# Will this change to a Trainium2 kernel pass its check?

The kernel runs 3 model parts in a row (pe, gru, lumina) on the 8 cores of one Trainium2 chip. It is written with Tile and Bass and kept as a source tree under src/, which a build step joins into one file. The check builds it, runs it in the instruction-level simulator with the race detector on, and compares the outputs with a reference. The source before the change passes.

## The change

~~~diff
--- a/src/gru/layer.py
+++ b/src/gru/layer.py
@@ -6,7 +6,7 @@
     up, (first, second) = k.up_done, load.input_weights(k)
     groups = (([first], k.wo_done, 1), ([second], up[0], 1), (load.recurrent_weights(k), up[3], 1), (between, up[7], 12), (load.output_weights(k), up[7], 1))
     for items, mark, chunks in groups:
-        k.stream.each(items, 3, chunks, [(k.pe, mark), (k.dve, k.x2_moved)])
+        k.stream.each(items, 4, chunks, [(k.pe, mark), (k.pool, k.x2_moved)])
 def small_loads(k, free):
     batch = Batch(k.tc, "gru_small")
     for line, mark in free:
--- a/src/pe/layer.py
+++ b/src/pe/layer.py
@@ -40,7 +40,7 @@
         k.pool.after(k.dve, projected.turns[2, 0].raw)
         k.sp.after(k.pool, k.pool.mark(nc.gpsimd.memset(sb.pe_xo[:, 1], 0.0)))
         load.own_rows(k, loads.own)
-        k.stream.each(down[:6], 3, 2)
+        k.stream.each(down, 3, 2)
     projected.late[2] = load_behind_projections
     def after_maxes():
         own.append(output.Own(k, loads.own, s.wide.read[s.wide.count - 1]))
@@ -57,11 +57,10 @@
     attention.run(k, projected, s, after_maxes, read)
     (own, first_tokens), read = own, read[0]
     k.x.off(k.sp, "mix2")
-    k.stream.each(down[6:], 2, 2)
     k.stream.each(down_last, 2, 8, [(k.pe, k.mod)])
-    h2, parts = output.run(k, s, own.mark, first_tokens, lambda i, ready: mlp.first_part(k, i, ready))
+    h2, parts = output.run(k, s, own.mark, first_tokens, lambda i, ready: mlp.first_part(k, i, ready), lambda mark, cols: mlp.move_residual(k, mark, cols))
     mod.send(k, read, [h2])
-    act, x2_mark = mlp.up(k, h2, parts)
+    act = mlp.up(k, h2, parts)
     tables.use(k, tables.GATES)
     for line in (k.act, k.dve):
         k.x.departed(line, k.x.so_far())
@@ -71,6 +70,6 @@
     k.gains = mod.gains(k)
     entry = gru_layer.Entry(k, gru_layer.small_loads(k, [(k.pe, k.up_done[0])]))
     angles = lumina_layer.Angles(k)
-    y = mlp.down(k, act, x2_mark, entry.chunk)
+    y = mlp.down(k, act, entry.chunk)
     return y, entry, angles
 
--- a/src/pe/mlp.py
+++ b/src/pe/mlp.py
@@ -43,10 +43,11 @@
             take_early()
         if j % 4 == 3:
             k.up_done[j // 4] = k.pe.n
-    bias = sb.v_bdls[:, :].unsqueeze(2).broadcast_to([P, KC, OWN])
-    k.dve.after(*ready)
-    k.x2_moved = k.dve.mark(nc.vector.tensor_tensor(out=sb.pe_x2[:, :, :], in0=sb.pe_x2e[:, :, :], in1=bias, op=ALU.add))
-    return act, k.x2_moved
+    return act
+def move_residual(k, mark, cols):
+    k.pool.after(k.dve, mark)
+    bias = k.sb.v_bdls[:, :].unsqueeze(2).broadcast_to([P, KC, cols.stop - cols.start])
+    k.x2_moved = k.pool.mark(k.nc.gpsimd.tensor_add(k.sb.pe_x2[:, :, cols], k.sb.pe_x2e[:, :, cols], bias))
 def output_chunk(k, y, m, ps, mark):
     k.dve.after(k.pe, mark)
     y[m] = k.dve.mark(
@@ -54,10 +55,10 @@
             out=k.sb.pe_y0[:, m], in0=ps, scalar=vectors.col(k, "pe_ls_m", m), in1=k.sb.pe_x2[:, m], op0=ALU.mult, op1=ALU.add
         )
     )
-def down(k, act, x2_mark, follow):
+def down(k, act, follow):
     nc, sb = k.nc, k.sb
     y = {}
-    k.dve.after(k.dve, x2_mark)
+    k.dve.after(k.pool, k.x2_moved)
     for m in range(NOW):
         ps = sb.bank(BANKS_DOWN[m % 4])[:, 0:OWN]
         k.pe.after(k.act, act[HC // 2])
--- a/src/pe/output.py
+++ b/src/pe/output.py
@@ -61,17 +61,19 @@
         self.norm.root()
     def finish(self):
         return self.k.dve, self.norm.finish(self.h2, vectors.col(self.k, "pe_b_m", 0, KC))
-def run(k, s, x_mark, first, part):
+def run(k, s, x_mark, first, part, move):
     second, third, parts = Tokens(k, 1, k.act), Tokens(k, 2, k.act), []
     scores = s.score_ring.read[s.score_ring.count - 1]
     ready = first.finish()
     second.products(free=[(k.dve, first.mark)])
     second.residual(x_mark)
     parts.append(part(0, (ready, scores)))
+    move(second.mark, slice(0, second.cols.stop))
     second.sums()
     third.products(free=[scores])
     k.wo_done = third.projected
     third.residual(x_mark)
+    move(third.mark, third.cols)
     parts.append(part(1, ()))
     second.root()
     for pair in s.kept[LAST]:
~~~

## Review

The change moves the residual-plus-bias add from the vector engine to the pool engine, splits it by token columns, and merges the two down-weight streams into one earlier call. The first question is how src/pe/layer.py orders the loads, the attention and the output stage.

~~~text
$ cat -n src/pe/layer.py | sed -n '1,80p'
1	from src.common import consts, tables, vectors
2	from src.common.lines import Batch
3	from src.gru import layer as gru_layer
4	from src.lumina import layer as lumina_layer
5	from src.lumina import load as lumina_load
6	from src.lumina import mod
7	from src.pe import attention, first, load, mlp, output
8	from src.pe.config import TILES
9	class Loads:
10	    def __init__(self, k):
11	        tc = k.tc
12	        self.early, self.late, self.consts, self.qkv = (Batch(tc, n) for n in ("early", "late", "consts", "qkv"))
13	        self.angles, self.own = Batch(tc, "angles"), Batch(tc, "own")
14	        self.x = [Batch(tc, f"x{t}") for t in range(TILES)]
15	def start(k):
16	    loads = Loads(k)
17	    load.x_and_weights(k, loads.x, loads.qkv)
18	    consts.load(k, loads.consts)
19	    tables.use(k, tables.GATES)
20	    vectors.load_early(k, loads.early)
21	    load.angles(k, loads.angles)
22	    k.pid = k.nc.partition_id()
23	    for key, out, in_ in lumina_load.mod_weights(k):
24	        k.stream.push(key, out, in_)
25	    vectors.load_late(k, loads.late)
26	    return loads
27	def run(k):
28	    nc, sb = k.nc, k.sb
29	    loads = start(k)
30	    loads.x[TILES - 1].done(k.sp)
31	    down, down_last = load.down_weights(k)
32	    for key, out, in_ in (*load.output_weights(k), *load.up_weights(k)):
33	        k.stream.push(key, out, in_)
34	    projected, s = first.run(k, loads)
35	    own, read = [], []
36	    def load_behind_projections():
37	        k.sp.after(k.pe, projected.last)
38	        k.sp.after(k.pe, projected.turns[2, 0].turned)
39	        k.sp.after(k.dve, projected.turns[2, 0].raw)
40	        k.pool.after(k.dve, projected.turns[2, 0].raw)
41	        k.sp.after(k.pool, k.pool.mark(nc.gpsimd.memset(sb.pe_xo[:, 1], 0.0)))
42	        load.own_rows(k, loads.own)
43	        k.stream.each(down[:6], 3, 2)
44	    projected.late[2] = load_behind_projections
45	    def after_maxes():
46	        own.append(output.Own(k, loads.own, s.wide.read[s.wide.count - 1]))
47	        t, free = output.Tokens(k, 0, k.dve), [s.narrow.read[s.narrow.count - 1]]
48	        own.append(t)
49	        products = [lambda m=m: t.products(range(m, m + 2), free) for m in range(0, 8, 2)]
50	        none = lambda: None
51	        return [*own[0].calls(), *products, lambda: t.residual(own[0].mark), none, none, t.sums, none, none, t.root]
52	    def columns(*blocks):
53	        k.mod = mod.columns(k, projected.silu, blocks)
54	    for i in range(5):
55	        projected.beside[i] = lambda i=i: columns(*range(2 * i, min(2 * i + 2, 9)))
56	    projected.beside[5] = lambda: read.append(mod.keep(k, k.mod))
57	    attention.run(k, projected, s, after_maxes, read)
58	    (own, first_tokens), read = own, read[0]
59	    k.x.off(k.sp, "mix2")
60	    k.stream.each(down[6:], 2, 2)
61	    k.stream.each(down_last, 2, 8, [(k.pe, k.mod)])
62	    h2, parts = output.run(k, s, own.mark, first_tokens, lambda i, ready: mlp.first_part(k, i, ready))
63	    mod.send(k, read, [h2])
64	    act, x2_mark = mlp.up(k, h2, parts)
65	    tables.use(k, tables.GATES)
66	    for line in (k.act, k.dve):
67	        k.x.departed(line, k.x.so_far())
68	        k.x.off(line, "mix2")
69	    gru_layer.prefetch(k, lumina_load.projection_weights(k))
70	    lumina_layer.prefetch_early(k)
71	    k.gains = mod.gains(k)
72	    entry = gru_layer.Entry(k, gru_layer.small_loads(k, [(k.pe, k.up_done[0])]))
73	    angles = lumina_layer.Angles(k)
74	    y = mlp.down(k, act, x2_mark, entry.chunk)
75	    return y, entry, angles
~~~

The question is which engine writes pe_x2e in src/pe/output.py, and which mark is handed to the caller for each group of token columns.

~~~text
$ cat -n src/pe/output.py | sed -n '1,80p'
1	from src.common import banks, consts, norm, tables, vectors
2	from src.common.names import ALU, P
3	from src.pe.attention import LAST
4	from src.pe.config import CHUNKS, EPS, FIRST, KC, OWN, WIDTH
5	BANKS_OWN = banks.of("own")
6	class Own:
7	    def __init__(self, k, batch, free):
8	        self.k = k
9	        batch.done(k.pe)
10	        k.pe.after(*free)
11	    def calls(self):
12	        return [lambda i=i: self.quarter(i) for i in range(4)]
13	    def quarter(self, i):
14	        k, nc, sb, half = self.k, self.k.nc, self.k.sb, i // 2
15	        ps = sb.bank_bf(BANKS_OWN[half])[:, 0 : 4 * OWN].rearrange("p (k t) -> p k t", k=4)
16	        for c in (2 * i, 2 * i + 1):
17	            nc.tensor.transpose(ps[:, c % 4, 0:P], sb.pe_xo[:, 0, c * P : (c + 1) * P], sb.k_ident[:, :])
18	            inst = nc.tensor.transpose(ps[:, c % 4, P:OWN], sb.pe_xo[:, 1, c * P : (c + 1) * P], sb.k_ident[:, 0:32])
19	        if i % 2:
20	            k.dve.after(k.pe, k.pe.mark(inst))
21	            k.dve.after(k.pool, k.cols)
22	            rows = slice(4 * half, 4 * half + 4)
23	            bias = sb.v_bols[:, rows].unsqueeze(2).broadcast_to([P, 4, OWN])
24	            self.mark = k.dve.mark(nc.vector.tensor_tensor(out=sb.pe_x2e[:, rows], in0=ps, in1=bias, op=ALU.add))
25	class Tokens:
26	    def __init__(self, k, j, line):
27	        sb, (_, _, _, _, n, at) = k.sb, CHUNKS[j]
28	        self.k, self.j, self.line, self.cols = k, j, line, slice(at, at + n)
29	        self.bank = sb.bank(banks.of(f"wo{j}"))[:, 0 : KC * n].rearrange("p (m t) -> p m t", t=n)
30	        self.x = sb.pe_x2e[:, :, self.cols]
31	        if j == 0:
32	            self.c, self.xb, sq, rs, self.h2 = sb.pe_c0[:, :, :], sb.pe_x2b0[:, :, :], sb.pe_sq0[:, :, :], sb.pe_rs0[:, :, :], sb.pe_h2a[:, :, :]
33	        else:
34	            c, late = (sb.pe_c, sb.pe_cb)[j - 1], slice(at - FIRST, at - FIRST + n)
35	            self.c, self.xb, sq, rs, self.h2 = c[:, :, :], sb.pe_x2b[:, :, late], sb.pe_sq[:, :, late], sb.pe_rstd[:, :, late], sb.pe_h2[:, :, late]
36	        self.norm = norm.Stepwise(k, line, self.x, self.xb, self.c, sq, rs, WIDTH, consts.eps(k, EPS), banks.of(f"norm{j}"))
37	    def products(self, chunks=range(KC), free=()):
38	        k, sb = self.k, self.k.sb
39	        k.x.arrived(k.pe, f"mix{self.j}")
40	        for i in range(2):
41	            k.stream.wait(k.pe, f"w_o{i}")
42	        for pair in free:
43	            k.pe.after(*pair)
44	        for m in chunks:
45	            for r in range(KC):
46	                w = sb.w_o[:, r, m * P : (m + 1) * P]
47	                inst = k.nc.tensor.matmul(self.bank[:, m], lhsT=w, rhs=sb.pe_mixall[:, r, self.cols], start=m + r == 0, stop=r == KC - 1, skip_group_check=True)
48	        if KC - 1 in chunks:
49	            self.projected = k.pe.mark(inst)
50	    def residual(self, x_mark):
51	        k, nc = self.k, self.k.nc
52	        k.dve.after(k.pe, self.projected)
53	        k.dve.after(k.dve, x_mark)
54	        k.dve.chain(nc.vector.tensor_mul(self.c, self.bank, self.norm.wide(vectors.col(k, "pe_ls_a", 0, KC))))
55	        self.mark = k.dve.mark(nc.vector.tensor_add(self.x, self.c, self.x))
56	        self.line.after(k.dve, self.mark)
57	        self.rounded = self.line, self.line.mark((nc.scalar.copy if self.line is k.act else nc.vector.tensor_copy)(self.xb, self.x))
58	    def sums(self):
59	        self.norm.sums(self.mark, self.rounded, vectors.col(self.k, "pe_g_m", 0, KC))
60	    def root(self):
61	        self.norm.root()
62	    def finish(self):
63	        return self.k.dve, self.norm.finish(self.h2, vectors.col(self.k, "pe_b_m", 0, KC))
64	def run(k, s, x_mark, first, part):
65	    second, third, parts = Tokens(k, 1, k.act), Tokens(k, 2, k.act), []
66	    scores = s.score_ring.read[s.score_ring.count - 1]
67	    ready = first.finish()
68	    second.products(free=[(k.dve, first.mark)])
69	    second.residual(x_mark)
70	    parts.append(part(0, (ready, scores)))
71	    second.sums()
72	    third.products(free=[scores])
73	    k.wo_done = third.projected
74	    third.residual(x_mark)
75	    parts.append(part(1, ()))
76	    second.root()
77	    for pair in s.kept[LAST]:
78	        k.pe.after(*pair)
79	    third.sums()
80	    second.finish()
~~~

The question is where the tiles pe_x2 and pe_x2e are placed, which lines use them, and where the stream object and x2_moved are defined and used.

~~~text
$ grep -rnE 'pe_x2|x2_moved|stream\b|class Stream' src
src/main.py:6:from src.common.stream import Stream
src/main.py:17:        self.stream, self.x = Stream(tc, self.sp), Exchange(tc, nc)
src/main.py:19:        self.gains = self.x2_moved = 0
src/pe/output.py:24:            self.mark = k.dve.mark(nc.vector.tensor_tensor(out=sb.pe_x2e[:, rows], in0=ps, in1=bias, op=ALU.add))
src/pe/output.py:30:        self.x = sb.pe_x2e[:, :, self.cols]
src/pe/output.py:32:            self.c, self.xb, sq, rs, self.h2 = sb.pe_c0[:, :, :], sb.pe_x2b0[:, :, :], sb.pe_sq0[:, :, :], sb.pe_rs0[:, :, :], sb.pe_h2a[:, :, :]
src/pe/output.py:35:            self.c, self.xb, sq, rs, self.h2 = c[:, :, :], sb.pe_x2b[:, :, late], sb.pe_sq[:, :, late], sb.pe_rstd[:, :, late], sb.pe_h2[:, :, late]
src/pe/output.py:41:            k.stream.wait(k.pe, f"w_o{i}")
src/pe/layer.py:24:        k.stream.push(key, out, in_)
src/pe/layer.py:33:        k.stream.push(key, out, in_)
src/pe/layer.py:43:        k.stream.each(down[:6], 3, 2)
src/pe/layer.py:60:    k.stream.each(down[6:], 2, 2)
src/pe/layer.py:61:    k.stream.each(down_last, 2, 8, [(k.pe, k.mod)])
src/pe/mlp.py:12:        k.stream.wait(k.pe, f"w_up{j // 4}")
src/pe/mlp.py:48:    k.x2_moved = k.dve.mark(nc.vector.tensor_tensor(out=sb.pe_x2[:, :, :], in0=sb.pe_x2e[:, :, :], in1=bias, op=ALU.add))
src/pe/mlp.py:49:    return act, k.x2_moved
src/pe/mlp.py:54:            out=k.sb.pe_y0[:, m], in0=ps, scalar=vectors.col(k, "pe_ls_m", m), in1=k.sb.pe_x2[:, m], op0=ALU.mult, op1=ALU.add
src/pe/mlp.py:69:                    k.stream.wait(k.pe, f"w_dn{j // 4}")
src/pe/mlp.py:77:    k.stream.wait(k.pe, "w_dn_last")
src/pe/plan.py:36:    ("pe_x2e", W_QKV, (P, 8, 160), F32, "att", "up"),
src/pe/plan.py:37:    ("pe_x2", A0, (P, 8, 160), F32, "up", "l_wo"),
src/pe/plan.py:39:    ("pe_x2b0", A0 + 27328, (P, 8, FIRST), BF, "att", "att"),
src/pe/plan.py:43:    ("pe_x2b", A0 + 5120, (P, 8, 96), BF, "wo", "wo"),
src/gru/output.py:18:            k.stream.wait(k.pe, f"g_w_o{i}")
src/gru/layer.py:9:        k.stream.each(items, 3, chunks, [(k.pe, mark), (k.dve, k.x2_moved)])
src/gru/steps.py:38:        k.stream.wait(k.pe, f"g_w_back{i}")
src/gru/steps.py:68:        k.stream.wait(k.pe, f"g_w_in{i}")
src/common/stream.py:2:class Stream:
src/lumina/output.py:11:        k.stream.wait(k.pe, f"l_w_o{i}")
src/lumina/layer.py:4:        k.stream.push(key, out, in_, [(k.pe, k.up_done[7])])
src/lumina/layer.py:7:        k.stream.pieces(key, pieces, [(k.pe, k.down_done)], 4)
src/lumina/mlp.py:12:        k.stream.wait(k.pe, key)
src/lumina/mlp.py:49:    k.stream.wait(k.pe, "l_down")
src/lumina/plan.py:74:MIDDLE_USE = ("k_mats", "k_eps", "v_cols", "w_dn_last", "pe_hid", "pe_x2", "pe_y0", "pe_y0n", "g_yT", "g_y1", "l_mod", "l_g2", "l_recv", "l_x2", "l_xT", "l_x2b", "l_c", "l_sq2", "l_rstd", "l_h2", "l_h2all", "l_rsall", "l_w_gate", "l_w_up", "l_sh2", "l_bgu")
src/lumina/mod.py:21:        k.stream.wait(k.pe, f"l_mod{i}")
src/lumina/fold.py:13:            self.k.stream.wait(line, f"l_qkv{i}")
~~~

The grep showed pe_x2 at A0 from phase up in src/pe/plan.py line 37. Hazards: early write of pe_x2 over wo or att tiles; earlier w_dn loads over live tiles; stream depth 4 against its semaphores; gru loads over pe_x2e after a pool wait; reader ordering. The question is which tiles share these bytes and phases.

~~~text
$ cat -n src/pe/plan.py | sed -n '1,80p'
1	from src.common.names import BF, F32, P
2	from src.pe.config import FIRST
3	W_QKV, W_O, W_UP, W_DN, A0 = 4096, 10240, 26624, 92160, 157696
4	X_TILES = W_DN + 45056
5	DN_COLS = 6 * P
6	ROWS = (
7	    ("w_qkv", W_QKV, (P, 3, 8, P), BF, "start", "qkv"),
8	    ("w_o", W_O, (P, 8, 1024), BF, "start", "wo"),
9	    ("w_up", W_UP, (P, 8, 8, 512), BF, "start", "up"),
10	    ("w_dn_last", W_DN, (P, 32, 2 * P), BF, "att", "l_wo"),
11	    ("w_dn", W_DN + 16384, (P, 32, DN_COLS), BF, "att", "down"),
12	    ("pe_x", X_TILES, (P, 10, 1024), BF, "start", "qkv"),
13	    ("pe_hT", A0, (P, 8, 1280), BF, "start", "qkv"),
14	    ("pe_hn", W_DN + 32768, (P, 4, 1024), BF, "start", "qkv"),
15	    ("pe_qb", A0 + 20736, (P, 2, 2, 512), BF, "start", "qkv"),
16	    ("pe_t1", A0 + 26624, (P, 2, 512), BF, "start", "qkv"),
17	    ("pe_t2", W_DN + 40960, (P, 2, 512), BF, "start", "qkv"),
18	    ("pe_cvb", A0 + 28672, (P, P), F32, "start", "qkv"),
19	    ("pe_qa", A0 + 29184, (P, 2, 1280), BF, "start", "att"),
20	    ("pe_ka", A0 + 34304, (P, 2, 1280), BF, "start", "att"),
21	    ("pe_va", A0 + 39424, (P, 10, 2, 66), BF, "start", "att"),
22	    ("pe_cosT", A0 + 44544, (P, 1280), BF, "start", "qkv"),
23	    ("pe_sinT", A0 + 47104, (P, 1280), BF, "start", "qkv"),
24	    ("pe_mixall", A0 + 49664, (P, 8, 160), BF, "start", "wo"),
25	    ("v_bqkv", A0 + 53504, (1, 3, P), BF, "start", "qkv"),
26	    ("pe_angn", A0 + 52224, (P, 2, 10, 32), BF, "start", "qkv"),
27	    ("pe_angx", W_DN + 43008, (P, 8, 2, 32, 2), BF, "start", "qkv"),
28	    ("pe_PT0", A0, (P, 10, 512), BF, "att", "att"),
29	    ("pe_PT1", A0 + 10240, (P, 10, 512), BF, "att", "att"),
30	    ("pe_m2", A0 + 20480, (P, 2, 4, 2), F32, "att", "att"),
31	    ("pe_m1", A0 + 20608, (P, 2, 4), BF, "att", "att"),
32	    ("pe_mixt", A0 + 20672, (P, 4, P), BF, "att", "att"),
33	    ("pe_rl", A0 + 21696, (P, 2, 4), F32, "att", "att"),
34	    ("pe_mix", A0 + 24768, (P, 8, 160), BF, "att", "wo"),
35	    ("pe_xo", A0 + 44544, (P, 2, 1024), BF, "att", "att"),
36	    ("pe_x2e", W_QKV, (P, 8, 160), F32, "att", "up"),
37	    ("pe_x2", A0, (P, 8, 160), F32, "up", "l_wo"),
38	    ("pe_c0", A0 + 21728, (P, 8, FIRST), F32, "att", "wo"),
39	    ("pe_x2b0", A0 + 27328, (P, 8, FIRST), BF, "att", "att"),
40	    ("pe_sq0", A0 + 42080, (P, 8, FIRST), BF, "att", "wo"),
41	    ("pe_h2a", A0 + 43104, (P, 8, FIRST), BF, "att", "wo"),
42	    ("pe_rs0", A0 + 52224, (P, 2, FIRST), F32, "att", "wo"),
43	    ("pe_x2b", A0 + 5120, (P, 8, 96), BF, "wo", "wo"),
44	    ("pe_c", A0 + 7680, (P, 8, 64), F32, "wo", "wo"),
45	    ("pe_cb", A0 + 11776, (P, 8, 32), F32, "wo", "wo"),
46	    ("pe_sq", A0 + 12800, (P, 8, 96), BF, "wo", "wo"),
47	    ("pe_h2", A0 + 15360, (P, 8, 96), BF, "wo", "up"),
48	    ("pe_rstd", A0 + 17920, (P, 2, 96), F32, "wo", "wo"),
49	    ("pe_hid", A0 + 29184, (P, 32, 160), BF, "wo", "l_wo"),
50	    ("pe_y0", A0 + 19200, (P, 8, 160), BF, "down", "l_wo"),
51	    ("pe_y0n", A0 + 21760, (P, 2, 1024), BF, "down", "l_wo"),
52	)
~~~

Line 2 of src/common/stream.py defines Stream. The question is what the second argument of each() means, and how queues, semaphores and frees are used by push, each and pieces.

~~~text
$ cat -n src/common/stream.py | sed -n '1,80p'
1	LANES = 6
2	class Stream:
3	    def __init__(self, tc, sp):
4	        self.sp = sp
5	        self.sems = [tc.alloc_semaphore(f"stream_{i}") for i in range(LANES)]
6	        self.count = 0
7	        self.at = {}
8	    def push(self, key, out, in_, free=(), most=LANES):
9	        i, lane = self.count, self.count % LANES
10	        if i >= most:
11	            self.arrived(self.sp, i - most)
12	        for line, mark in free:
13	            self.sp.after(line, mark)
14	        self.sp.e.dma_start(out=out, in_=in_).then_inc(self.sems[lane], 16)
15	        self.at[key] = i
16	        self.count += 1
17	    def pieces(self, key, parts, free=(), most=LANES):
18	        for i, (out, in_) in enumerate(parts):
19	            self.push((key, i), out, in_, free, most)
20	        self.at[key] = self.count - 1, len(parts)
21	    def each(self, loads, most, chunks, free=()):
22	        for key, out, in_ in loads:
23	            whole = [(out, in_)] if len(out.shape) < 3 else []
24	            parts = whole or [(out[:, i : i + chunks], in_[:, i : i + chunks]) for i in range(0, out.shape[1], chunks)]
25	            self.pieces(key, parts, free, most)
26	    def wait(self, line, key):
27	        last, count = self.at[key] if isinstance(self.at[key], tuple) else (self.at[key], 1)
28	        for i in range(max(last - count + 1, last - LANES + 1), last + 1):
29	            self.arrived(line, i)
30	    def arrived(self, line, i):
31	        lane, value = i % LANES, 16 * (i // LANES + 1)
32	        name = f"stream_{lane}"
33	        if line.seen.get(name, 0) < value:
34	            line.e.wait_ge(self.sems[lane], value)
35	            line.seen[name] = value
~~~

The diff changes the depth of the stream and the guard line in src/gru/layer.py. The question is which loads wait for x2_moved.

~~~text
$ cat -n src/gru/layer.py | sed -n '1,70p'
1	from src.common import banks, tables
2	from src.common.lines import Batch
3	from src.common.warm import warm
4	from src.gru import load, output, state, steps
5	def prefetch(k, between):
6	    up, (first, second) = k.up_done, load.input_weights(k)
7	    groups = (([first], k.wo_done, 1), ([second], up[0], 1), (load.recurrent_weights(k), up[3], 1), (between, up[7], 12), (load.output_weights(k), up[7], 1))
8	    for items, mark, chunks in groups:
9	        k.stream.each(items, 3, chunks, [(k.pe, mark), (k.dve, k.x2_moved)])
10	def small_loads(k, free):
11	    batch = Batch(k.tc, "gru_small")
12	    for line, mark in free:
13	        k.pool.after(line, mark)
14	    load.small(k, batch)
15	    return batch
16	class Entry:
17	    def __init__(self, k, small):
18	        self.k, self.g, self.small, self.blank = k, steps.Steps(), small, state.blank(k)
19	    def chunk(self, c, mark):
20	        if c == 0:
21	            state.first(self.k, self.g, self.small, self.blank)
22	        self.last = mark
23	def run(k, entry, start, fold, angles):
24	    g, late = entry.g, output.Output(k, 2, 1, banks.of("late"))
25	    def seed():
26	        k.pe.after(k.act, fold.rows)
27	        warm(k, banks.of("warm_gru"), 2)
28	        late.seed()
29	    def beside(parts):
30	        return lambda: [part() for part in parts]
31	    fills = {3: (fold.scale, fold.scale), 4: (fold.scale, fold.scale), 5: (fold.scale, fold.keep_shift)}
32	    steps.run(k, g, entry.last, {0: start, 4: beside((angles, fold.shift)), 5: seed}, fills)
33	    tables.use(k, tables.ATTENTION)
34	    return g, late
35	class Early:
36	    def __init__(self, k, g):
37	        self.k, self.g, self.part = k, g, output.Output(k, 0, 2, (banks.of("early"),))
38	    def seed(self, i):
39	        self.part.seed((i,))
40	    def make(self):
41	        self.made = self.part.add(self.g, 0)
42	    def keep(self):
43	        k = self.k
44	        k.act.after(k.pe, self.made)
45	        self.kept = k.act.mark(k.nc.scalar.copy(k.sb.g_yT[:, :, :], self.part.banks[0]))
46	    def rows(self):
47	        k = self.k
48	        return k.act, output.rows(k, k.sb.g_yT[:, :, :], (k.act, self.kept), banks.of("rows1_early"), k.sb.g_y1[:, 0], k.act)
~~~

Stream lanes are semaphores with a count per six pushes; pe_x2e lies at W_QKV, and pe_x2 shares A0 with pe_PT0. The new pool marks precede the second and third norm finishes. The question is whether the norm reads or writes its x argument after that mark.

~~~text
$ cat -n src/common/norm.py | sed -n '1,80p'
1	from src.common.names import ACT, ALU, P
2	def sums(k, parts, bank, n):
3	    for i, part in enumerate(parts):
4	        mark = sum_part(k, part, bank, n, i == 0, i == len(parts) - 1)
5	    return mark
6	def sum_part(k, part, bank, n, first, last):
7	    rows, line, mark = part
8	    k.pe.after(line, mark)
9	    inst = k.nc.tensor.matmul(k.sb.bank(bank)[:, 0:n], lhsT=k.sb.k_ones[:, :], rhs=rows, start=first, stop=last)
10	    return k.pe.mark(inst) if last else 0
11	def root(k, bank, n, mark, width, eps, ln, rstd):
12	    nc = k.nc
13	    k.act.after(k.pe, mark)
14	    m = k.act.mark(nc.scalar.activation(out=ln, in_=k.sb.bank(bank)[:, 0:n], func=ACT.Ln, scale=1.0 / width, bias=eps))
15	    k.act.after(k.act, m)
16	    m = k.act.mark(nc.scalar.activation(out=rstd, in_=ln, func=ACT.Exp, scale=-0.5))
17	    return m
18	def finish(steps):
19	    while True:
20	        try:
21	            next(steps)
22	        except StopIteration as end:
23	            return end.value
24	class Stepwise:
25	    def __init__(self, k, line, x, xb, c, sq, rs, width, eps, banks):
26	        self.k, self.line, self.x, self.xb, self.c, self.sq, self.rs = k, line, x, xb, c, sq, rs
27	        self.width, self.eps, self.banks, self.chunks, self.n = width, eps, banks, x.shape[1], x.shape[2]
28	    def row(self, ap):
29	        return ap.unsqueeze(1).broadcast_to([P, self.chunks, self.n])
30	    def wide(self, column):
31	        return column.unsqueeze(2).broadcast_to([P, self.chunks, self.n])
32	    def sums(self, x_mark, ready, gain):
33	        k, nc = self.k, self.k.nc
34	        total = sums(k, [(self.xb[:, i], *ready) for i in range(self.chunks)], self.banks[0], self.n)
35	        k.dve.after(k.pe, total)
36	        k.dve.after(k.dve, x_mark)
37	        mean = self.row(k.sb.bank(self.banks[0])[:, 0 : self.n])
38	        centred = k.dve.mark(nc.vector.scalar_tensor_tensor(out=self.c, in0=mean, scalar=-1.0 / self.width, in1=self.x, op0=ALU.mult, op1=ALU.add))
39	        self.line.after(k.dve, centred)
40	        inst = nc.vector.tensor_mul(self.sq, self.c, self.c) if self.line is k.dve else nc.scalar.activation(out=self.sq, in_=self.c, func=ACT.Square)
41	        self.squared = self.line.mark(inst)
42	        k.pool.after(self.line, self.squared)
43	        self.gained = k.pool.chain(nc.gpsimd.tensor_mul(self.c, self.c, self.wide(gain)))
44	    def root(self):
45	        total = sums(self.k, [(self.sq[:, i], self.line, self.squared) for i in range(self.chunks)], self.banks[1], self.n)
46	        self.rooted = root(self.k, self.banks[1], self.n, total, self.width, self.eps, self.rs[:, 1], self.rs[:, 0])
47	    def finish(self, out, bias):
48	        k, nc = self.k, self.k.nc
49	        k.dve.after(k.pool, self.gained)
50	        k.dve.after(k.act, self.rooted)
51	        k.dve.chain(nc.vector.tensor_mul(self.c, self.c, self.row(self.rs[:, 0])))
52	        return k.dve.mark(nc.vector.tensor_add(out, self.c, self.wide(bias)))
53	def split_norm(k, x_mark, x, total, c, sq, ln, rstd, chunks, n, width, eps, banks, out, gain, parts, follow):
54	    nc = k.nc
55	    k.dve.after(k.pe, total)
56	    k.dve.after(k.dve, x_mark)
57	    mean = k.sb.bank(banks[0])[:, 0:n].unsqueeze(1).broadcast_to([P, chunks, n])
58	    centred = k.dve.chain(nc.vector.scalar_tensor_tensor(out=c, in0=mean, scalar=-1.0 / width, in1=x, op0=ALU.mult, op1=ALU.add))
59	    k.act.after(k.dve, centred)
60	    squared = k.act.mark(nc.scalar.activation(out=sq, in_=c, func=ACT.Square))
61	    for i, part in enumerate(parts):
62	        wide = gain[:, part].unsqueeze(2).broadcast_to([P, part.stop - part.start, n])
63	        follow(i, k.dve.mark(nc.vector.tensor_mul(out[:, part], c[:, part], wide)))
64	    yield
65	    return root(k, banks[1], n, sums(k, [(sq[:, i], k.act, squared) for i in range(chunks)], banks[1], n), width, eps, ln, rstd)
~~~

The row list of src/pe/plan.py covers that stage only. The question is which rows of the gru plan lie in the W_QKV, W_DN and A0 areas.

~~~text
$ grep -rnE '^    \("[a-z].*\"[a-z_]+\"\),|^[A-Z_, 0-9]+ = ' src/gru/plan.py
3:W0 = 4096
4:G0 = A0 + 29184 + 10240
5:ROWS = (
6:    ("g_w_in", W0, (P, 6, 2304), BF, "down", "gru"),
7:    ("g_w_back", W0 + 27648, (P, 6, 2304), BF, "down", "gru"),
8:    ("g_w_o", W0 + 55296, (P, 6, 768), BF, "down", "l_wo"),
9:    ("g_h", G0, (P, 192), F32, "down", "gru"),
10:    ("g_hs", G0 + 768, (P, 192), F32, "gru", "gru"),
11:    ("g_hb", G0 + 1536, (P, 192), BF, "down", "gru"),
12:    ("g_hT", G0 + 1920, (P, 6, 7, 32), BF, "down", "l_wo"),
13:    ("g_zh", G0 + 4608, (P, 192), F32, "gru", "gru"),
14:    ("g_nu", G0 + 5376, (P, 192), F32, "gru", "gru"),
15:    ("g_zhb", G0 + 6144, (P, 192), BF, "gru", "gru"),
16:    ("g_nub", G0 + 6528, (P, 192), BF, "gru", "gru"),
17:    ("g_b_in", G0 + 6912, (1, 2304), BF, "down", "gru"),
18:    ("g_b_o", G0 + 11520, (1, 768), BF, "down", "l_wo"),
19:    ("g_r", A0 + 25856, (P, 192), F32, "gru", "gru"),
20:    ("g_z", A0 + 26624, (P, 192), F32, "gru", "gru"),
21:    ("g_n", A0 + 27392, (P, 192), F32, "gru", "gru"),
22:    ("g_t", A0 + 28160, (P, 192), F32, "gru", "gru"),
23:    ("g_y1", W_DN + 16384, (P, 2, 768), BF, "gru", "l_wo"),
24:    ("g_yT", A0 + 17664, (P, 6, 64), BF, "gru", "l_wo"),
~~~

The layer file showed that attention.run precedes output.run. The question is who writes and reads pe_PT0.

~~~text
$ cat -n src/pe/attention.py | sed -n '1,80p'
1	from collections import defaultdict
2	from src.common import banks, softmax, tables
3	from src.common.names import AXIS, P
4	from src.pe.config import CHUNKS, SCALE, TILES
5	PIECES = ((0, 512), (512, 768))
6	BANKS_NARROW, BANKS_WIDE, BANKS_FIRST = banks.of("max")[:1], banks.of("max")[1:2], banks.of("max_first")[::2]
7	BANKS_SCORE, BANKS_OUT, BANKS_EARLY = banks.of("score"), banks.of("out"), banks.of("tile")
8	JOBS = [(j, h) for j in range(len(CHUNKS)) for h in range(2)]
9	LAST = len(CHUNKS) - 1
10	EACH = 65
11	WAIT, SPARE = 2, 11
12	EARLY = 2
13	DIVIDE, TURN = 1, 2
14	class State:
15	    def __init__(self, k):
16	        self.narrow, self.wide, self.wide_first = (softmax.Pass(slots) for slots in (BANKS_NARROW, BANKS_WIDE, BANKS_FIRST))
17	        self.score_ring, self.early_ring = softmax.Pass(BANKS_SCORE), softmax.Pass(BANKS_EARLY)
18	        self.rows, self.scored, self.weighed, self.divided, self.turned, self.kept = {}, {}, {}, {}, {}, {}
19	        self.first, self.maxes, row = [], [], None
20	        for i, job in enumerate(JOBS):
21	            first, second, finish = max_units(k, self, job, i < EARLY)
22	            self.first += first if i < EARLY else []
23	            units = second if i < EARLY else [unit for pair in zip(first, second) for unit in pair]
24	            self.maxes += [*units[:2], *([row] if row else []), *units[2:]]
25	            row = finish
26	        self.maxes += [lambda: None, row]
27	    def early(self, k, count):
28	        for _ in range(count):
29	            self.first.pop(0)()
30	def max_units(k, s, job, early):
31	    sb, nc = k.sb, k.nc
32	    j, h = job
33	    _, _, t0, n, _, _ = CHUNKS[j]
34	    tiles = n // P
35	    m, marks = sb.pe_m1[:, h, 0:tiles], []
36	    def unit(t, i):
37	        k0, width = PIECES[i]
38	        ring = ((s.early_ring if early else s.narrow), (s.wide if s.score_ring.count else s.wide_first))[i]
39	        softmax.max_unit(k, ring, sb.pe_qa[:, h, t0 + t * P : t0 + (t + 1) * P], sb.pe_ka[:, h], k0, width, sb.pe_m2[:, h, t, i : i + 1])
40	        if (t, i) == (tiles - 1, 1):
41	            k.dve.after(*ring.read[ring.count - 1])
42	            marks.append(k.dve.mark(nc.vector.reduce_max(out=m, in_=sb.pe_m2[:, h, 0:tiles], axis=AXIS.X)))
43	    def finish():
44	        copier = k.act if job == JOBS[0] else k.dve
45	        s.rows[job] = copier, softmax.max_rows(k, m, marks[0], tiles, s.narrow, sb.pe_qa[64:65, h, t0 : t0 + n], copier)
46	    return [lambda t=t: unit(t, 0) for t in range(tiles)], [lambda t=t: unit(t, 1) for t in range(tiles)], finish
47	def units_of(job):
48	    tiles = 512 // CHUNKS[job[0]][3]
49	    return [(job, t, tiles) for t in range(0, TILES, tiles)]
50	def score(k, s, job, t, tiles):
51	    sb, (j, h) = k.sb, job
52	    _, _, t0, n, _, _ = CHUNKS[j]
53	    probs = (sb.pe_PT0, sb.pe_PT1)[h]
54	    if t == 0:
55	        k.pe.after(*s.rows[job])
56	    free = (k.pe, s.weighed.get((j - 1, h, t + tiles - 1)))
57	    keys = [sb.pe_ka[:, h, u * P : (u + 1) * P] for u in range(t, t + tiles)]
58	    s.scored[job, t] = softmax.score_unit(k, s.score_ring, sb.pe_qa[:, h, t0 : t0 + n], keys, n, SCALE, probs[:, t : t + tiles, 0:n], free)
59	def outputs(k, job):
60	    tiles = CHUNKS[job[0]][3] // P
61	    return k.sb.bank(BANKS_OUT[job[1]])[:, 0 : tiles * EACH].rearrange("p (t e) -> p t e", e=EACH)
62	def value(k, s, job, t, tiles):
63	    sb, (j, h) = k.sb, job
64	    n = CHUNKS[j][3]
65	    probs, out = (sb.pe_PT0, sb.pe_PT1)[h], outputs(k, job)
66	    if t == 0:
67	        k.pe.after(k.dve, s.divided.get((j - 1, h)))
68	        for pair in s.kept.get(j - 1, ()) if h == 1 else ():
69	            k.pe.after(*pair)
70	    for u in range(t, t + tiles):
71	        inst = softmax.weigh_unit(k, out, sb.pe_va[:, u, h, 0:EACH], probs[:, u, 0:n], s.scored[job, t], u == 0, u == TILES - 1)
72	    s.weighed[j, h, t + tiles - 1] = k.pe.mark(inst)
73	def divide(k, s, job):
74	    sb, (j, h) = k.sb, job
75	    out = outputs(k, job)
76	    tiles = out.shape[1]
77	    rec = sb.pe_rl[:, h, 0:tiles]
78	    k.dve.after(k.pe, s.weighed[j, h, TILES - 1])
79	    k.dve.after(k.pe, s.turned.get(j - 1))
80	    k.dve.chain(k.nc.vector.reciprocal(rec, out[:, :, 64]))
~~~

src/common/norm.py line 38 reads pe_x2e on the vector engine in sums, after the new pool mark of the same group, while g_w_in at 4096 overlays pe_x2e. The question is which waits exist on the sync engine in the whole of src/.

~~~text
$ grep -rnE 'k\.sp\b|self\.sp\b|nc\.sync|sp\.after' src
src/main.py:16:        self.pool, self.sp = Line(tc, nc.gpsimd, "pool"), Line(tc, nc.sync, "sp")
src/main.py:17:        self.stream, self.x = Stream(tc, self.sp), Exchange(tc, nc)
src/pe/layer.py:30:    loads.x[TILES - 1].done(k.sp)
src/pe/layer.py:37:        k.sp.after(k.pe, projected.last)
src/pe/layer.py:38:        k.sp.after(k.pe, projected.turns[2, 0].turned)
src/pe/layer.py:39:        k.sp.after(k.dve, projected.turns[2, 0].raw)
src/pe/layer.py:41:        k.sp.after(k.pool, k.pool.mark(nc.gpsimd.memset(sb.pe_xo[:, 1], 0.0)))
src/pe/layer.py:59:    k.x.off(k.sp, "mix2")
src/pe/load.py:7:        tiles[t].load(k.nc.sync, k.sb.pe_x[:, t], k.ins["pe_x"][t * 128 : (t + 1) * 128, :])
src/pe/load.py:10:            weights.load(k.nc.sync, k.sb.w_qkv[:, i], k.ins[name][:, :].rearrange("(p k) n -> p k n", k=8))
src/pe/load.py:13:        batch.load(k.nc.sync, k.sb.pe_angn[:, i], k.ins[name][:, :].rearrange("(t p) d -> p t d", p=128))
src/pe/load.py:18:    batch.load(nc.sync, sb.pe_xo[:, 0], mine[0:1, 0:8].squeeze(0))
src/pe/load.py:19:    batch.load(nc.sync, sb.pe_xo[0:32, 1], mine[0:1, 8:10].squeeze(0))
src/schedule.py:61:            out.arrived(k, k.sp)
src/schedule.py:62:        k.x.arrived(k.sp, "h2b")
src/schedule.py:64:    y0.store(k, k.outs[0], slice(0, 768), (k.nc.sync,) * 2)
src/schedule.py:67:        y0_last.arrived(k, k.sp)
src/schedule.py:72:        y2[0].arrived(k, k.sp)
src/schedule.py:75:        y2[1].arrived(k, k.sp)
src/schedule.py:76:    y2[1].store(k, k.outs[2], slice(768, 1536), (k.nc.sync, k.nc.scalar))
src/common/stream.py:4:        self.sp = sp
src/common/stream.py:11:            self.arrived(self.sp, i - most)
src/common/stream.py:13:            self.sp.after(line, mark)
src/common/stream.py:14:        self.sp.e.dma_start(out=out, in_=in_).then_inc(self.sems[lane], 16)
src/common/results.py:31:        rows, queues = self.buf[:, :, :, :].rearrange("i c b d -> (i c b) d"), queues or (k.nc.sync,)
src/common/vectors.py:42:    ins, engine = k.ins, k.nc.sync
~~~

Before g_w_in the sync engine waits at src/pe/layer.py lines 30, 37-39 and 41, and for x.off of mix2, k.mod, wo_done, the pool mark and stream lanes. The third rounded copy is issued before the third move, which does not wait for it; the centring is issued after that move. The question is which bytes the first gru load writes.

~~~text
$ grep -rnE 'def |g_w_in|src|return' src/gru/load.py
1:from src.gru.config import EACH, GROUPS, UNIT_ROWS
2:def input_weights(k):
3:    src = k.ins["gru_w_in"][:, :].rearrange("(k p) n -> p k n", p=128)
4:    return [(f"g_w_in{i}", k.sb.g_w_in[:, 3 * i : 3 * i + 3], src[:, 3 * i : 3 * i + 3]) for i in range(2)]
5:def by_unit(name, dst, src):
6:    return [(f"{name}{i}", dst[at : at + n, chunk], src[unit : unit + n, :]) for i, (chunk, at, unit, n) in enumerate(UNIT_ROWS)]
7:def recurrent_weights(k):
8:    return by_unit("g_w_back", k.sb.g_w_back, k.ins["gru_w_back"])
9:def output_weights(k):
10:    return by_unit("g_w_o", k.sb.g_w_o, k.ins["gru_w_o"])
11:def small(k, batch):
~~~

The load at src/gru/load.py line 4 starts at row 0 of g_w_in, which lies over pe_x2e. The question is which engine writes the region that holds v_bdls, and whether the pool add would need a wait for it.

~~~text
$ grep -rnE 'bdls|bols|def turn|k\.pool|gpsimd|k\.act|k\.dve|late' src/common/vectors.py
18:    ("v_bols", 2560, (P, 8), F32, "start", "end"),
19:    ("v_bdls", 2592, (P, 8), F32, "start", "end"),
36:    sb, ins, engine = k.sb, k.ins, k.nc.gpsimd
41:def load_late(k, batch):
49:def turn(k, batch, bank):
54:    k.act.after(k.pe, k.pe.mark(nc.tensor.transpose(ps, sb.v_rows[0:n, :], sb.k_ident[0:n, 0:n])))
55:    k.pool.after(k.act, k.act.mark(nc.scalar.copy(sb.v_cols[:, 0:n], ps)))
56:    nc.gpsimd.tensor_mul(sb.v_bols[:, :], col(k, "pe_b_o", 0, 8), col(k, "pe_ls_a", 0, 8))
57:    return k.pool.chain(nc.gpsimd.tensor_mul(sb.v_bdls[:, :], col(k, "pe_b_down", 0, 8), col(k, "pe_ls_m", 0, 8)))
~~~

Line 57 of src/common/vectors.py writes v_bdls on the pool engine and chains, so the pool add is ordered. What the check reports for g_w_in over pe_x2e is the question.

## Verdict

1. The change computes pe_x2 on pool in output.run, after the second and the third residual, frees the GRU loads by that pool mark, loads w_dn groups 6 and 7 earlier and raises the depth of the GRU prefetch loads to 4.
2. pe_x2e is W_QKV=4096, 8*160*4=5120 bytes, ending at 9216. g_w_in row 0 covers 4096 to 4096+2304*2=8704.
3. Before, x2_moved was a vector mark after h2, hence after each norm's reads of pe_x2e.
4. Now the third move precedes third.sums. norm.py line 38 (vector) still reads pe_x2e there, and the scalar copy of output.py line 57 reads it beside the move. The second group is covered: its gained op (norm.py 42-43) precedes the third move on pool.
5. The sync engine waits for mix2, k.mod, wo_done (third.projected), the pool mark and stream lanes. None covers those third-group reads: this should fire as a data race.
6. Closed: v_bdls is chained on pool (vectors.py 57). pe_PT0 under pe_x2 is read by PE before second.products, which the vector mark follows. Down waits for the pool mark. Depth 4 is below 6 lanes.
7. Open, weighed lower: w_dn groups 6 and 7 over pe_x tiles 4 to 9 (layer.py 37-41 waits, norm.py of pe not read), and lane order at the 3 to 2 switch.

Forecast: data race.

## The check

~~~text
tile_stack_pe_gru_lumina.py: 47 modules, 2352 lines
E   concourse.bass_interp.WorkerRaceCondition: Worker process crashed during simulation: 1 (exit code 1), 2 (exit code 1), 3 (exit code 1), 4 (exit code 1), 5 (exit code 1), 6 (exit code 1), 7 (exit code 1), 8 (exit code 1)
E   Worker 1 raised bass_rust.RaceCondition: Single-core race (core 0)
E   WRITE(timed_kernel/g_w_in_155) without proper synchronization with prior op READ(timed_kernel/pe_x2e_139) which is Activation instruction #98, but this WRITE is only synchronized with Activation instructions through #97. The current op is SDMA packets on HWDGE queue of SP (qSPDynamicHW) engines 0,1,2,3,4,5,6,7,8,9,10,11,12,13,14,15 (#65 on engine 0).
E   Prior Instruction I-2104 : ACT TensorCopy wait:S[line_dve]>=123 out=[dt.bfloat16@timed_kernel/pe_x2b_146_set+64:[[768, 128], [96, 8], [1, 32]]] in=[dt.float32@timed_kernel/pe_x2e_139_set+128:[[1280, 128], [160, 8], [1, 32]]]  update:S[line_act]++1 layer=timed_kernel
E   Current Instruction I-2749 :  SP DMACopy wait:S[line_pool]>=51 out=[dt.bfloat16@timed_kernel/g_w_in_155_set:[[13824, 128], [1, 2304]]] in=[dt.bfloat16@gru_w_in_set:[[2304, 128], [1, 2304]]] queue=qSPDynamicHW mode=Copy oob_is_err=True cce_op=AluOpType.bypass single_packet=False ant_dge_precooked=True  update:S[stream_3]+=16 layer=timed_kernel
E   Prior READ AP: PhysicalAccessPattern(ap=[[1280, 128], [160, 8], [1, 32]], offset=128, dtype=dt.float32, dynamic_ap_info=None, memref='timed_kernel/pe_x2e_139', memsetref='timed_kernel/pe_x2e_139_set', shape_register=None, bass_ap=None)
E   Current WRITE AP: PhysicalAccessPattern(ap=[[13824, 128], [1, 2304]], offset=0, dtype=dt.bfloat16, dynamic_ap_info=None, memref='timed_kernel/g_w_in_155', memsetref='timed_kernel/g_w_in_155_set', shape_register=None, bass_ap=None)
E   Shadow view of prior READ:1121
E   Shadow view of current WRITE:1191
E   Prior Instruction Traceback:
E     File "test_sim_stack_pe_gru_lumina.py", line 1161, in test_tile_stack_pe_gru_lumina
E       _rtest()
E     File "test_sim_stack_pe_gru_lumina.py", line 867, in test_tile_stack_pe_gru_lumina
E       _ret = tile_stack_pe_gru_lumina_kernel(tc, ins, outs)
E     File "src/main.py:35, in tile_stack_pe_gru_lumina_kernel
E       schedule__run(k)
E     File "src/schedule.py:15, in schedule__run
E       schedule__stages(k)
E     File "src/schedule.py:21, in schedule__stages
E       y, entry, angles = pe_layer__run(k)
E     File "src/pe/layer.py:61, in pe_layer__run
E       h2, parts = pe_output__run(k, s, own.mark, first_tokens, lambda i, ready: pe_mlp__first_part(k, i, ready), lambda mark, cols: pe_mlp__move_residual(k, mark, cols))
E     File "src/pe/output.py:75, in pe_output__run
E       third.residual(x_mark)
E     File "src/pe/output.py:57, in residual
E       self.rounded = self.line, self.line.mark((nc.scalar.copy if self.line is k.act else nc.vector.tensor_copy)(self.xb, self.x))
E   Current Instruction Traceback:
E     File "test_sim_stack_pe_gru_lumina.py", line 1161, in test_tile_stack_pe_gru_lumina
E       _rtest()
E     File "test_sim_stack_pe_gru_lumina.py", line 867, in test_tile_stack_pe_gru_lumina
E       _ret = tile_stack_pe_gru_lumina_kernel(tc, ins, outs)
E     File "src/main.py:35, in tile_stack_pe_gru_lumina_kernel
E       schedule__run(k)
E     File "src/schedule.py:15, in schedule__run
E       schedule__stages(k)
E     File "src/schedule.py:21, in schedule__stages
E       y, entry, angles = pe_layer__run(k)
E     File "src/pe/layer.py:68, in pe_layer__run
E       gru_layer__prefetch(k, lumina_load__projection_weights(k))
E     File "src/gru/layer.py:9, in gru_layer__prefetch
...
E     File "src/common/stream.py:14, in push
E       self.sp.e.dma_start(out=out, in_=in_).then_inc(self.sems[lane], 16)
E   caused by RuntimeError: in instruction I-2749: OpDebugInfo(OpDebugInfoData { op_name: None, tensorizer_id: None, filename: Some("tile_stack_pe_gru_lumina.py"), lineno: Some(148), bass_funcname: Some("common_stream__Stream.push"), kernel_name: Some("test_tile_stack_pe_gru_lumina:timed_kernel"), 
E   (The other workers' errors are in this exception's `raised`, and on stderr.)
1 failed
~~~

## Finding the cause

The run answered with a data race: the write of g_w_in over pe_x2e, freed by line_pool at 51, is not ordered after the scalar read made in third.residual. The question for this patch is whether freeing the loads by the pool mark of the third norm's gain step, which waits for both later readers, removes that race.

The message names the first g_w_in load, pushed by src/gru/layer.py line 9, against the scalar copy of pe_x2e into pe_x2b at src/pe/output.py line 57. g_w_in starts at 4096, as pe_x2e does. The load waits for line_pool at 51, the x2_moved mark of the third move. That move waits for the vector mark of the residual alone, so the scalar copy runs beside it, and the centring at src/common/norm.py line 38 reads pe_x2e later. Before the change the mark was a vector add after h2, behind both readers. The changed guard in src/gru/layer.py set the race off. The gained mark at norm.py line 43 waits for the squaring, which follows the scalar copy on its engine and waits for the centring.

~~~diff
--- a/src/gru/layer.py
+++ b/src/gru/layer.py
@@ -6,7 +6,7 @@
     up, (first, second) = k.up_done, load.input_weights(k)
     groups = (([first], k.wo_done, 1), ([second], up[0], 1), (load.recurrent_weights(k), up[3], 1), (between, up[7], 12), (load.output_weights(k), up[7], 1))
     for items, mark, chunks in groups:
-        k.stream.each(items, 4, chunks, [(k.pe, mark), (k.pool, k.x2_moved)])
+        k.stream.each(items, 4, chunks, [(k.pe, mark), (k.pool, k.x2_read)])
 def small_loads(k, free):
     batch = Batch(k.tc, "gru_small")
     for line, mark in free:
--- a/src/pe/output.py
+++ b/src/pe/output.py
@@ -79,6 +79,7 @@
     for pair in s.kept[LAST]:
         k.pe.after(*pair)
     third.sums()
+    k.x2_read = third.norm.gained
     second.finish()
     parts.append(part(2, ()))
     third.root()
~~~

The race of g_w_in with pe_x2e should be gone, since the pool mark now follows both reads and the third move. The check will likely pass. Of the open points, the race detector raised nothing on w_dn before this load.

~~~text
tile_stack_pe_gru_lumina.py: 47 modules, 2353 lines
Relative error of output 0 in the simulator: 2.944e-03
Relative error of output 1 in the simulator: 4.072e-03
Relative error of output 2 in the simulator: 4.547e-03
1 passed
~~~

The fix was run again with one part left out at a time (lines of the changed kernel):
- src/gru/layer.py:9: needed; without it: E   concourse.bass_interp.WorkerRaceCondition: Worker process crashed during simulation: 1 (exit code 1), 3 (exit code 1), 4 (exit code 1), 5 (exit code 1), 6 (exit code 1), 7 (exit code 1), 8 (exit c
- src/pe/output.py:82: needed; without it: E   AttributeError: 'Kern' object has no attribute 'x2_read'

## Why

The changed kernel failed with a RaceCondition: the first g_w_in load, pushed by src/gru/layer.py line 9, wrote over pe_x2e, since both tiles start at 4096. The load waited for line_pool at 51, the mark of the third move_residual. That move waits for the vector residual mark, not for the scalar copy at src/pe/output.py line 57, the read the message names. The centring at src/common/norm.py line 38 also reads pe_x2e later; the runs do not isolate its share. With third.norm.gained as guard the check passed; with the src/gru/layer.py edit left out, WorkerRaceCondition returned.

To carry away: the g_w_in load failed behind the mark of one reader of pe_x2e with another beside it, and held behind a mark that followed the scalar copy and the centring.

Read before the verdict: src/pe/layer.py:1-80, src/pe/output.py:1-80, src/pe/plan.py:1-80, src/common/stream.py:1-80, src/gru/layer.py:1-70, src/common/norm.py:1-80, src/pe/attention.py:1-80.
